# Will this change to a Trainium2 kernel pass its check?

The kernel runs 3 model parts in a row (swinl, vae, smol135) on the 8 cores of one Trainium2 chip. It is written with Tile and Bass and kept as a source tree under src/, which a build step joins into one file. The check builds it, runs it in the instruction-level simulator with the race detector on, and compares the outputs with a reference. The source before the change passes.

## The change

~~~diff
--- a/src/schedule.py
+++ b/src/schedule.py
@@ -140,19 +140,20 @@
     total = {r: sum(s.get(r, 0) for s in sent) for r in range(v_config.IN)}
     return lambda: settle(k, cc, gone, total, [key_board.whole(), value_board.whole()])
 GAPS = dict(
-    projected=(2, 0),
+    projected=(0, 1),
     selected=(0, 0),
-    turned=(2, 0),
-    queued=(2, 0),
-    scored=(1, 0),
+    turned=(0, 2),
+    queued=(0, 0),
+    scored=(3, 0),
     raised=(1, 0),
     weighted=(0, 0),
-    valued=(0, 4),
-    sent=(4, 3),
-    summed=(4, 0),
-    added=(3, 0),
-    hidden=(1, 2),
-    parted=(6, 0),
+    valued=(2, 0),
+    mixed=(0, 4),
+    sent=(5, 0),
+    summed=(0, 0),
+    added=(1, 0),
+    hidden=(3, 0),
+    parted=(11, 0),
 )
 def smol(k, settle_positions):
     work = Filler({name: pieces for name, (pieces, _) in GAPS.items()})
@@ -160,7 +161,7 @@
     def gap(name):
         work.gap(name)
         if count := GAPS[name][1]:
-            consts.warm(k, k.ps("v_pTp").bitcast(F32), count)
+            consts.warm(k, k.ps("v_s1")[:], count)
     every = own.tray(k).whole()
     with block(k, [k.sb("m_mixes")[:], k.sb("m_parts")[:], every], 2 + len(own.SENDERS)) as cc:
         mixes_landed, parts_landed, *rows_landed = cc.sems
@@ -178,6 +179,7 @@
         m_attend.mix(k, cc, mixes_landed)
         k.step("m_mlp")
         m_qkv.tokens(k)
+        gap("mixed")
         gap("sent")
         k.nc.scalar.preload_act_table_set("silu_and_others")
         m_mlp.project(k, gap)
--- a/src/vae/own.py
+++ b/src/vae/own.py
@@ -31,7 +31,7 @@
     score = [each(lambda k, j, i=i: _products(k, i, j), range(2)) for i in range(2)]
     low, soft = each(_maximum, range(2)), each(_weights, range(2))
     scale, turned = each(_scale, range(2)), each(_turn, range(2))
-    out = [*score[0], *score[1], low[0], soft[0], low[1], soft[1], scale[0], turned[0], scale[1], turned[1]]
+    out = [*score[0], low[0], soft[0], *score[1], low[1], soft[1], scale[0], turned[0], scale[1], turned[1]]
     out += each(_sums, range(KT)) + each(_mix, range(KT))
     return out + each(_project, range(KT)) + each(_rows, range(2))
 def _halves(k, i):
~~~

## Review

The diff alters the GAPS counts, the target tile of the warm call, and the piece order in src/vae/own.py. What do smol and its gap calls look like in src/schedule.py, and which steps run between them?

~~~text
$ cat -n src/schedule.py | sed -n '138,215p'
138	    s_store.store(k, rows)
139	    settle_rows()
140	    total = {r: sum(s.get(r, 0) for s in sent) for r in range(v_config.IN)}
141	    return lambda: settle(k, cc, gone, total, [key_board.whole(), value_board.whole()])
142	GAPS = dict(
143	    projected=(2, 0),
144	    selected=(0, 0),
145	    turned=(2, 0),
146	    queued=(2, 0),
147	    scored=(1, 0),
148	    raised=(1, 0),
149	    weighted=(0, 0),
150	    valued=(0, 4),
151	    sent=(4, 3),
152	    summed=(4, 0),
153	    added=(3, 0),
154	    hidden=(1, 2),
155	    parted=(6, 0),
156	)
157	def smol(k, settle_positions):
158	    work = Filler({name: pieces for name, (pieces, _) in GAPS.items()})
159	    work.add(*own.pieces(k))
160	    def gap(name):
161	        work.gap(name)
162	        if count := GAPS[name][1]:
163	            consts.warm(k, k.ps("v_pTp").bitcast(F32), count)
164	    every = own.tray(k).whole()
165	    with block(k, [k.sb("m_mixes")[:], k.sb("m_parts")[:], every], 2 + len(own.SENDERS)) as cc:
166	        mixes_landed, parts_landed, *rows_landed = cc.sems
167	        k.step("m_in")
168	        cache.pad_scores(k)
169	        m_qkv.run(k, gap)
170	        k.step("m_attn")
171	        m_attend.scores(k, gap)
172	        m_attend.turn_weights(k)
173	        m_attend.shares(k)
174	        gap("weighted")
175	        m_attend.values(k)
176	        gap("valued")
177	        m_attend.spread_shares(k)
178	        m_attend.mix(k, cc, mixes_landed)
179	        k.step("m_mlp")
180	        m_qkv.tokens(k)
181	        gap("sent")
182	        k.nc.scalar.preload_act_table_set("silu_and_others")
183	        m_mlp.project(k, gap)
184	        m_mlp.hidden(k, gap)
185	        m_mlp.down(k, cc, parts_landed)
186	        settle_positions()
187	        gap("parted")
188	        assert not work.pieces
189	        own.send(k, cc, rows_landed)
190	    own.store(k)
191	    m_mlp.finish(k)
192	def run(tc, ins, outs):
193	    arena = Arena(STEPS, all_buffers())
194	    with ExitStack() as stack:
195	        arena.open(tc, stack)
196	        s_qkv.blank_keys(tc.nc, arena.sbuf("s_k"))
197	        k = Kit(tc, ins, outs, arena)
198	        stream = Stream(k, ins["swinl_b_o"].rearrange("(a c) -> a c", a=1)[:, 0:32])
199	        with tc.manual_schedule():
200	            prepare(k, stream)
201	            swinl(k, stream)
202	            smol(k, vae(k, stream))
~~~

smol takes its pieces from own.pieces, hands them out by GAPS, asserts at line 188 that no piece is left, and warms into v_pTp at line 163. The second file of the diff holds the pieces: which tiles does each one write and read, and how many pieces are there?

~~~text
$ cat -n src/vae/own.py | sed -n '1,80p'
1	from src.common.base import ALU, BF, FN
2	from src.common.exchange import Board, Tray, copies_at, post, to_root_apart
3	from src.common.products import accumulate, channels
4	from src.common.softmax import low, weights
5	from src.common.turns import turn, turn_tiles
6	from src.vae import qkv
7	from src.vae.config import CH, IN, KT, LAST, N, ROWS, TILE, TILES
8	from src.vae.plan import COLS
9	FULL = 512
10	def _keys(row):
11	    return row.rearrange("(p f) -> p f", p=128)
12	def _values(row):
13	    return row.rearrange("(i p c) -> p i c", i=2, p=TILE)
14	def boards(k):
15	    return Board(k, "keys", 128 * KT * N, IN, BF), Board(k, "values", N * CH, IN, BF)
16	def stage_keys(k, board):
17	    post(k, board, _keys, k.sb("v_k")[:].rearrange("p t n -> p (t n)"))
18	def stage_values(k, board):
19	    post(k, board, _values, k.sb("v_v")[:])
20	def fetch_keys(k, board):
21	    copies_at(k, range(IN), [(k.sb("v_ks")[:].rearrange("p r t n -> p r (t n)"), board.whole().rearrange("r (p f) -> p r f", p=128))])
22	def fetch_values(k, board):
23	    rows = board.whole().rearrange("r (n c) -> (r n) c", c=CH)[:ROWS].rearrange("(j p) c -> p j c", p=128)
24	    half = TILES // 2
25	    copies_at(k, range(IN), [(k.sb("v_vs")[:, part], rows[:, part]) for part in (slice(0, half), slice(half, TILES))])
26	def queries(k):
27	    for o in range(KT):
28	        qkv.own_queries(k, o, k.ps(f"v_vp{o % 2}")[:, :N])
29	def pieces(k):
30	    each = lambda work, items: [lambda x=x: work(k, x) for x in items]
31	    score = [each(lambda k, j, i=i: _products(k, i, j), range(2)) for i in range(2)]
32	    low, soft = each(_maximum, range(2)), each(_weights, range(2))
33	    scale, turned = each(_scale, range(2)), each(_turn, range(2))
34	    out = [*score[0], *score[1], low[0], soft[0], low[1], soft[1], scale[0], turned[0], scale[1], turned[1]]
35	    out += each(_sums, range(KT)) + each(_mix, range(KT))
36	    return out + each(_project, range(KT)) + each(_rows, range(2))
37	def _halves(k, i):
38	    rest = ROWS - FULL
39	    return k.ps("v_s2" if i else "v_s0")[:TILE], k.ps("v_s1")[:TILE, i * rest : (i + 1) * rest]
40	def _products(k, i, j):
41	    full = FULL // N
42	    cut = FULL - full * N
43	    parts = [(slice(0, full), slice(0, N)), (slice(full, full + 1), slice(0, cut))]
44	    if j:
45	        parts = [(slice(full, full + 1), slice(cut, N)), (slice(IN - 1, IN), slice(0, LAST))]
46	    at, out = 0, _halves(k, i)[j]
47	    for cores, rows in parts:
48	        keys = lambda t: k.sb("v_ks")[:, cores, t, rows]
49	        shape = keys(0).shape
50	        acc = out[:, at : at + shape[1] * shape[2]].rearrange("p (r f) -> p r f", f=shape[2])
51	        accumulate(k, acc, [(k.sb("v_q")[:, t, i * TILE : (i + 1) * TILE], keys(t)) for t in range(KT)])
52	        at += shape[1] * shape[2]
53	def _maximum(k, i):
54	    soft = k.sb("v_soft")[:, i]
55	    for j, part in enumerate(_halves(k, i)):
56	        low(k, soft[:, j : j + 1], part)
57	    k.nc.vector.tensor_tensor(out=soft[:, 0:1], in0=soft[:, 0:1], in1=soft[:, 1:2], op=ALU.min)
58	def _weights(k, i):
59	    p, soft = k.sb("v_p")[:, i], k.sb("v_soft")[:, i]
60	    for j, part in enumerate(_halves(k, i)):
61	        out = p[:, j * FULL : j * FULL + part.shape[1]]
62	        weights(k, out, part, soft[:, 0:1], soft[:, j + 1 : j + 2])
63	def _scale(k, i):
64	    nc, p, total = k.nc, k.sb("v_p")[:, i], k.sb("v_soft")[:, i, 1:3]
65	    nc.vector.tensor_add(out=total[:, 0:1], in0=total[:, 0:1], in1=total[:, 1:2])
66	    nc.vector.reciprocal(out=total[:, 0:1], in_=total[:, 0:1])
67	    nc.vector.tensor_scalar(out=p, in0=p, scalar1=total[:, 0:1], scalar2=None, op0=ALU.mult)
68	def _turn(k, i):
69	    acc = k.ps("v_pTp")[:, : TILES * TILE].rearrange("p (j q) -> p j q", q=TILE)
70	    turn_tiles(k, lambda j: acc[:, j, :], k.sb("v_p")[:, i])
71	    k.nc.vector.tensor_copy(out=k.sb("v_pT")[:, :, i * TILE : (i + 1) * TILE], in_=acc)
72	def _place(k, bank, part):
73	    return k.ps(f"v_s{bank % 3}")[:, part * N : (part + 1) * N]
74	def _sum(k, o):
75	    return _place(k, o, o // 3)
76	def _projected(k, o):
77	    return _place(k, o + 1, 2 - o // 3)
78	def _sums(k, o):
79	    vs, pT = k.sb("v_vs"), k.sb("v_pT")
80	    accumulate(k, _sum(k, o), [(vs[:, j, o * 128 : (o + 1) * 128], pT[:, j, :]) for j in range(TILES)])
~~~

The diff of src/schedule.py shows the warm call now aimed at v_s1 in place of v_pTp, under a Filler that counts pieces. Where are v_s1, v_pTp, warm and Filler defined and used over the whole of src/?

~~~text
$ grep -rnE 'v_s[01]|v_pTp|def warm|warm\(|class Filler|gap\(|v_s\{|"v_s' src
src/swinl/proj.py:31:    busy = lambda count: warm(k, k.ps("s_warm2")[:], count)
src/swinl/norm.py:15:        warm(k, k.ps("s_warm")[:], 1)
src/swinl/norm.py:19:    warm(k, k.ps("s_warm")[:], 9)
src/vae/norm.py:15:    mean, square, spread = raw[..., 1], k.sb("v_square")[:].rearrange("p (t c e) -> p t c e", t=KT, c=2), raw[..., 2]
src/vae/norm.py:24:    nc, total, acc = k.nc, k.sb("v_sum"), k.ps("v_mean")
src/vae/norm.py:50:    nc, send, recv = k.nc, k.sb("v_send1"), k.sb("v_recv1")
src/vae/norm.py:70:    send, recv = k.sb("v_send2"), k.sb("v_recv2")
src/vae/norm.py:77:    send, recv = k.sb("v_send3"), k.sb("v_recv3")
src/vae/tail.py:16:    nc, s, p, out = k.nc, k.ps("v_st")[:TAIL, :N], k.sb("v_pt"), k.sb("v_part")
src/vae/tail.py:25:    pTp = k.ps("v_st")[:, 256 : 256 + TAIL].bitcast(BF).rearrange("p (i n) -> p i n", i=2)
src/vae/tail.py:33:    nc, parts, share, diag = k.nc, k.sb("v_parts"), k.sb("v_share"), k.sb("v_diag")
src/vae/plan.py:12:        sb("v_square", [PARTS, KT * 4], "v_gn1", "v_gn3", F32),
src/vae/plan.py:13:        sb("v_send1", [PARTS, STATS + 8], "v_gn1", "v_conv1", F32),
src/vae/plan.py:15:        sb("v_send2", [PARTS, STATS], "v_conv1", "v_conv1", F32),
src/vae/plan.py:17:        sb("v_send3", [PARTS, STATS + tail], "v_conv2", "v_gn3", F32),
src/vae/plan.py:19:        sb("v_sum", [PARTS, 2 * KT], "v_gn1", "v_gn3", F32),
src/vae/plan.py:45:        sb("v_share", [TAIL, 4, IN], "v_tail", "v_tail", F32),
src/vae/plan.py:50:        ps("v_st", [TILE, 512], "v_tail", "v_tail"),
src/vae/plan.py:61:        sb("v_soft", [TILE, 2, 3], "m_in", "m_mlp", F32),
src/vae/plan.py:67:        *[ps(f"v_s{i}", [PARTS, 512], "m_in", "m_mlp", at=i + i // 2) for i in range(3)],
src/vae/plan.py:68:        ps("v_pTp", [PARTS, 1024], "m_attn", "m_mlp", BF, at=2),
src/vae/conv.py:39:    send = k.sb("v_send3")
src/vae/own.py:39:    return k.ps("v_s2" if i else "v_s0")[:TILE], k.ps("v_s1")[:TILE, i * rest : (i + 1) * rest]
src/vae/own.py:54:    soft = k.sb("v_soft")[:, i]
src/vae/own.py:59:    p, soft = k.sb("v_p")[:, i], k.sb("v_soft")[:, i]
src/vae/own.py:64:    nc, p, total = k.nc, k.sb("v_p")[:, i], k.sb("v_soft")[:, i, 1:3]
src/vae/own.py:69:    acc = k.ps("v_pTp")[:, : TILES * TILE].rearrange("p (j q) -> p j q", q=TILE)
src/vae/own.py:73:    return k.ps(f"v_s{bank % 3}")[:, part * N : (part + 1) * N]
src/vae/own.py:89:    acc = (k.ps("v_pTp")[:TILE], k.ps("v_s0")[:TILE].bitcast(BF))[i][:, :CH]
src/schedule.py:43:    consts.warm(k, k.ps("s_warm")[:], 10)
src/schedule.py:81:        consts.warm(k, k.ps("v_warm")[:], count)
src/schedule.py:90:    stream.behind(k.sb("v_send1"))
src/schedule.py:98:    stream.behind(k.sb("v_send2"))
src/schedule.py:108:    stream.behind(k.sb("v_send3"))
src/schedule.py:160:    def gap(name):
src/schedule.py:161:        work.gap(name)
src/schedule.py:163:            consts.warm(k, k.ps("v_pTp").bitcast(F32), count)
src/schedule.py:174:        gap("weighted")
src/schedule.py:176:        gap("valued")
src/schedule.py:181:        gap("sent")
(53 lines in all)
~~~

v_s1 holds the second halves of both score rows (own.py line 39) and later sums (line 73); the new warm target is that tile, at plan.py line 67. How many columns and rows does the warm helper write, and with which start flags?

~~~text
$ cat -n src/common/consts.py | sed -n '1,60p'
1	from concourse import bass
2	from src.common.arena import sb
3	from src.common.base import ALU, F32, PARTS
4	def plan(first, last):
5	    return [
6	        sb("eye", [PARTS, PARTS], first, last),
7	        sb("eye32", [PARTS, PARTS], first, last, F32),
8	        sb("minus_eye", [PARTS, PARTS], first, last),
9	        sb("ones", [PARTS, PARTS], first, last),
10	        sb("group_mean", [PARTS, PARTS], first, last, F32),
11	        sb("minus_half", [PARTS, 16], first, last, F32),
12	        sb("edge", [PARTS, 4], first, last, F32),
13	    ]
14	def band(nc, out, width, low, high, fill):
15	    n = out.shape[1]
16	    nc.gpsimd.affine_select(out=out, in_=out, pattern=[[-width, n]], compare_op=ALU.is_ge, fill=fill, base=-low, channel_multiplier=1)
17	    nc.gpsimd.affine_select(out=out, in_=out, pattern=[[width, n]], compare_op=ALU.is_ge, fill=fill, base=high, channel_multiplier=-1)
18	def build(k):
19	    nc = k.nc
20	    eye, eye32, ones = k.sb("eye"), k.sb("eye32"), k.sb("ones")
21	    nc.gpsimd.memset(ones[:], 1.0)
22	    nc.gpsimd.memset(k.sb("minus_half")[:], -0.5)
23	    nc.gpsimd.memset(eye32[:], 1.0)
24	    band(nc, eye32[:], 1, 0, 0, 0.0)
25	    nc.vector.tensor_copy(out=eye[:], in_=eye32[:])
26	    nc.vector.tensor_scalar(out=k.sb("minus_eye")[:], in0=eye[:], scalar1=-1.0, scalar2=None, op0=ALU.mult)
27	def build_group_mean(k, width, cores):
28	    nc, g = k.nc, k.sb("group_mean")
29	    groups = PARTS // width
30	    nc.gpsimd.memset(g[:], 1.0 / (width * cores))
31	    view = g[:].rearrange("p (g w) -> p g w", w=width)
32	    for pattern, base, mult in (([[-width, groups], [0, width]], 0, 1), ([[width, groups], [0, width]], width - 1, -1)):
33	        nc.gpsimd.affine_select(out=view, in_=view, pattern=pattern, compare_op=ALU.is_ge, fill=0.0, base=base, channel_multiplier=mult)
34	def build_edge(k, table):
35	    k.nc.sync.dma_start(out=k.sb("edge")[:], in_=table[bass.ds(k.pid, 1), :].to_broadcast([PARTS, table.shape[1]]))
36	def warm(k, acc, count):
37	    ones, (n, width) = k.sb("ones"), acc.shape
38	    wide = ones[:, 0:1].to_broadcast([PARTS, width])
39	    for _ in range(count):
40	        k.nc.tensor.matmul(acc, lhsT=ones[:, :n], rhs=wide, start=True, stop=True)
~~~

The listing from the same grep broke off at 40 of 53 lines, so Filler and the gap calls inside m_qkv, m_attend and m_mlp were not shown. Where do the gap names of the diff stand over the whole of src/, and how does Filler count its pieces?

~~~text
$ grep -rnE '[^_]gap\(|class Filler|Filler|self\.pieces|pieces\.pop|pieces\[|def add\(|self\.counts?' src
src/schedule.py:7:from src.common.filler import Filler
src/schedule.py:78:    keys = Filler()
src/schedule.py:158:    work = Filler({name: pieces for name, (pieces, _) in GAPS.items()})
src/schedule.py:160:    def gap(name):
src/schedule.py:161:        work.gap(name)
src/schedule.py:174:        gap("weighted")
src/schedule.py:176:        gap("valued")
src/schedule.py:181:        gap("sent")
src/schedule.py:187:        gap("parted")
src/common/filler.py:1:class Filler:
src/common/filler.py:3:        self.pieces, self.gaps = [], dict(gaps or {})
src/common/filler.py:4:    def add(self, *pieces):
src/common/filler.py:5:        self.pieces += pieces
src/common/filler.py:7:        for _ in range(min(count, len(self.pieces))):
src/common/filler.py:8:            self.pieces.pop(0)()
src/common/filler.py:9:    def gap(self, name):
src/common/filler.py:12:        self.run(len(self.pieces))
src/common/stream.py:11:        self.k, self.count, self.source = k, 0, source
src/common/stream.py:21:        k, landed = self.k, self.ring[self.count % RING]
src/common/stream.py:22:        self.count += 1
src/common/signal.py:3:        self.sem, self.count = k.tc.alloc_semaphore(name), 0
src/common/signal.py:6:        self.count += 1
src/common/signal.py:10:        return self.sem, self.count
src/common/exchange.py:55:        self.name, self.count = name, count
src/common/exchange.py:62:        pairs = [[r for r in (q, q + 1) if r < self.count] for q in range(0, self.count, 2)]
src/smol/mlp.py:16:    gap("summed")
src/smol/mlp.py:22:    gap("added")
src/smol/mlp.py:34:    gap("hidden")
src/smol/attend.py:20:    gap("scored")
src/smol/attend.py:22:    gap("raised")
src/smol/qkv.py:28:    gap("projected")
src/smol/qkv.py:44:    gap("selected")
src/smol/qkv.py:51:    gap("turned")
src/smol/qkv.py:59:    gap("queued")
~~~

The grep placed v_s0, v_s1 and v_s2 at plan.py line 67 with at=i + i // 2, and v_pTp at line 68 with at=2. Who else lies in those PSUM banks from m_in to m_mlp?

~~~text
$ cat -n src/vae/plan.py | sed -n '40,80p'
40	        sb("v_keymask", [1, N], "s_begin", "v_tail"),
41	        sb("v_pt", [TAIL, N], "v_tail", "v_tail"),
42	        sb("v_ptT", [TILE, 2, TAIL], "v_tail", "v_tail"),
43	        sb("v_part", [TAIL, CH // 2 + 2], "v_tail", "v_tail", F32),
44	        sb("v_parts", [TAIL, 8, CH // 2 + 2], "s_begin", "v_tail", F32),
45	        sb("v_share", [TAIL, 4, IN], "v_tail", "v_tail", F32),
46	        sb("v_diag", [TAIL, IN, TAIL], "v_tail", "v_tail"),
47	        sb("v_mixt", [PARTS, KT, TAIL], "v_tail", "v_tail"),
48	        sb("v_yt", [PARTS, KT, TAIL], "v_tail", "m_mlp"),
49	        ps("v_qtp", [PARTS, 3, KT, TAIL], "v_gn3", "v_tail"),
50	        ps("v_st", [TILE, 512], "v_tail", "v_tail"),
51	        ps("v_ot", [TAIL, CH], "v_tail", "v_tail"),
52	    ]
53	def own_plan():
54	    return [
55	        sb("v_q", [PARTS, KT, N], "v_tail", "m_mlp"),
56	        sb("v_k", [PARTS, KT, N], "v_gn3", "m_mlp"),
57	        sb("v_v", [TILE, 2, CH], "v_gn3", "m_mlp"),
58	        sb("v_ks", [PARTS, IN, KT, N], "v_gn1", "m_mlp"),
59	        sb("v_vs", [PARTS, TILES, CH], "v_conv1", "m_mlp"),
60	        sb("v_p", [TILE, 2, ROWS], "m_in", "m_mlp"),
61	        sb("v_soft", [TILE, 2, 3], "m_in", "m_mlp", F32),
62	        sb("v_pT", [PARTS, TILES, N], "m_in", "m_mlp"),
63	        sb("v_mixT", [PARTS, KT, N], "m_in", "m_mlp"),
64	        sb("v_yT", [PARTS, KT, N], "m_in", "m_mlp"),
65	        sb("v_all", [TILE, IN, 2, CH], "m_pre", "m_mlp"),
66	        sb("v_y", [TILE, 2, CH], "m_pre", "m_mlp"),
67	        *[ps(f"v_s{i}", [PARTS, 512], "m_in", "m_mlp", at=i + i // 2) for i in range(3)],
68	        ps("v_pTp", [PARTS, 1024], "m_attn", "m_mlp", BF, at=2),
69	    ]
70	def plan():
71	    out = COLS.plan("s_begin", "v_gn1", "m_mlp")
72	    out += [sb(f"v_wc{i}", [PARTS, 3, KT, CH], "s_mlp", f"v_conv{i}") for i in (1, 2)]
73	    out += [sb(f"v_w{n}", [PARTS, KT, CH], "s_mlp", dict(k="v_gn3", v="v_tail").get(n, "m_mlp")) for n in "qkvo"]
74	    out += [sb("v_h3", [PARTS, KT, N], "v_gn3", "m_mlp"), *[ps(f"v_kp{i}", [PARTS, 512], "v_gn3", "v_gn3") for i in range(2)], *[ps(f"v_vp{i}", [PARTS, CH], "v_tail", "v_tail") for i in range(2)]]
75	    return out + norm_plan() + conv_plan() + tail_plan() + own_plan()
76	def small_loads(k):
77	    rows = [[k.ins["vae_b_c1c"].rearrange("(a c) -> a c", a=1), k.ins["vae_time"][0:1, :]], [k.ins["vae_b_c2c"].rearrange("(a c) -> a c", a=1)]]
78	    out = [Load(f"v_brows{i}", [(k.sb(f"v_brows{i}")[j : j + 1], src) for j, src in enumerate(of)]) for i, of in enumerate(rows, 1)]
79	    return COLS.loads(k) + out
80	def _tall(src):
~~~

The warm helper writes its whole target with start=True (consts.py lines 36 to 40), so mixed would write all 512 columns of v_s1; plan.py lines 67 and 68 place the tiles, but no other tenant was shown. Hazards: scores of v_s1 overwritten while unread, an early read, a leftover piece at the assert, a shared bank, an engine order. Does Filler pop in list order with the GAPS count?

~~~text
$ cat -n src/common/filler.py | sed -n '1,12p'
1	class Filler:
2	    def __init__(self, gaps=None):
3	        self.pieces, self.gaps = [], dict(gaps or {})
4	    def add(self, *pieces):
5	        self.pieces += pieces
6	    def run(self, count):
7	        for _ in range(min(count, len(self.pieces))):
8	            self.pieces.pop(0)()
9	    def gap(self, name):
10	        self.run(self.gaps.pop(name))
11	    def drain(self):
12	        self.run(len(self.pieces))
~~~

The gap grep placed scored and raised at attend.py lines 20 and 22, while schedule.py calls values, spread_shares and mix around valued and mixed. Does anything in attend.py read v_s1 or run own pieces between score piece four and the new warm, and are the two gaps called once?

~~~text
$ cat -n src/smol/attend.py | sed -n '1,80p'
1	from src.common.base import ALU, AX, FN
2	from src.common.exchange import spread
3	from src.common.products import side_by_side
4	from src.common.softmax import low, weights
5	from src.common.turns import turn_tiles
6	from src.smol.config import COLS, DH, G, HALVES, KV, NEW, SEQ, class_tiles, row
7	def scores(k, gap):
8	    nc, s, q, kT = k.nc, k.ps("m_s"), k.sb("m_q"), k.sb("m_kT")
9	    flat = s[:].rearrange("p j c -> p (j c)")
10	    last, pairs = SEQ * KV - 1, range(SEQ * KV)
11	    for c0 in (0, 512):
12	        ends = [(half, j0, min(n * 128, c0 + 512)) for half, (j0, n) in enumerate(HALVES)]
13	        out = lambda half, c1: flat[64 * half : 64 * half + 64, c0:c1]
14	        keys = lambda i, j0, c1: kT[:, i, j0 * 128 + c0 : j0 * 128 + c1]
15	        side_by_side(k, [(out(half, c1), [(q[:, i, :], keys(i, j0, c1)) for i in pairs]) for half, j0, c1 in ends])
16	    for i in range(SEQ * KV):
17	        nc.tensor.matmul(flat[96:128, NEW : NEW + 1], lhsT=q[DH:, i, 32:], rhs=k.sb("m_knew")[DH:, i : i + 1], start=i == 0, stop=i == last)
18	    m, p = k.sb("m_max"), k.sb("m_p")
19	    low(k, m[:, 0:1], flat[:, 0:COLS])
20	    gap("scored")
21	    weights(k, p[:], flat[:, 0:COLS], m[:, 0:1], m[:, 1:2])
22	    gap("raised")
23	def turn_weights(k):
24	    nc, acc = k.nc, k.ps("m_pTp")
25	    turn_tiles(k, lambda j: acc[:, j, :], k.sb("m_p")[:])
26	    nc.vector.tensor_copy(out=k.sb("m_pT")[:], in_=acc[:])
27	def values(k):
28	    nc, pT, acc, v = k.nc, k.sb("m_pT"), k.ps("m_s")[:, 0, : SEQ * KV * DH], k.sb("m_v")
29	    out = acc.rearrange("p (i e) -> p i e", e=DH)
30	    for j in range(max(n for _, n in HALVES)):
31	        for c in range(4):
32	            parts, tiles = slice(32 * c, 32 * c + 32), class_tiles(c)
33	            if j < len(tiles):
34	                stop = j == len(tiles) - 1 and c < 3
35	                nc.tensor.matmul(out[parts], lhsT=pT[:, j, parts], rhs=v[:, :, tiles[j], :], start=j == 0, stop=stop)
36	    nc.tensor.matmul(acc[96:128, :], lhsT=pT[:, NEW // 128, 96:128], rhs=k.sb("m_vnew")[:], start=False, stop=True)
37	    nc.scalar.copy(out=k.sb("m_pv")[:], in_=acc)
38	def shares(k):
39	    nc, m, side, acc, one = k.nc, k.sb("m_max"), k.sb("m_side"), k.ps("m_few")[0:1, 0:256].rearrange("a (i c) -> a i c", i=2), k.sb("eye32")
40	    for i in range(2):
41	        nc.tensor.transpose(acc[:, i, :], m[:, i : i + 1], one[:])
42	    nc.vector.tensor_copy(out=side[:, 0:2, :], in_=acc)
43	    neg, total, d, w, wl = (side[:, i, :].rearrange("a (g r) -> a g r", g=4) for i in range(5))
44	    small = side[:, 5, :]
45	    across = lambda a: a.rearrange("a g r -> a r g")
46	    nc.vector.tensor_reduce(out=small[:, 0:32], in_=across(neg), axis=AX.X, op=ALU.min)
47	    nc.vector.tensor_tensor(out=d, in0=small[:, 0:32].unsqueeze(1).to_broadcast([1, 4, 32]), in1=neg, op=ALU.subtract)
48	    nc.scalar.activation(out=w, in_=d, func=FN.Exp)
49	    nc.vector.tensor_tensor(out=wl, in0=w, in1=total, op=ALU.mult)
50	    nc.vector.tensor_reduce(out=small[:, 32:64], in_=across(wl), axis=AX.X, op=ALU.add)
51	    nc.vector.reciprocal(out=small[:, 64:96], in_=small[:, 32:64])
52	    nc.vector.tensor_tensor(out=d, in0=w, in1=small[:, 64:96].unsqueeze(1).to_broadcast([1, 4, 32]), op=ALU.mult)
53	def spread_shares(k):
54	    nc, back = k.nc, k.ps("m_few")[:, 256:257]
55	    nc.tensor.matmul(back, lhsT=k.sb("m_side")[:, 2, :], rhs=k.sb("eye32")[0:1, 0:1], start=True, stop=True)
56	    nc.vector.tensor_scalar(out=k.sb("m_weight")[:], in0=k.sb("m_stack")[:], scalar1=back, scalar2=None, op0=ALU.mult)
57	def mix(k, cc, landed):
58	    nc, acc, pv, w, out = k.nc, k.ps("m_few")[:, 288 : 288 + 2 * SEQ * G].rearrange("p (b s g) -> p b s g", b=SEQ, s=2), k.sb("m_pv"), k.sb("m_weight"), k.sb("m_mix")
59	    for h in range(KV):
60	        lo, s = (h % 2) * DH, h // 2
61	        for b in range(SEQ):
62	            at = (b * KV + h) * DH
63	            nc.tensor.matmul(acc[lo : lo + DH, b, s, :], lhsT=pv[:, at : at + DH], rhs=w[:, row(h, b) : row(h, b) + G], start=True, stop=True)
64	    nc.vector.tensor_copy(out=out[:, :, 0], in_=acc[:, :, 0])
65	    nc.vector.tensor_copy(out=out[:DH, :, 1], in_=acc[:DH, :, 1])
66	    spread(cc, landed, k.sb("m_mixes")[:], out[:].rearrange("p b s g -> p (b s g)"))
~~~

The gap grep placed projected, selected, turned and queued at qkv.py lines 28, 44, 51 and 59. Are those called once, outside of loops, and does tokens, which runs before mixed, touch a gap or a tile of the own attention?

~~~text
$ cat -n src/smol/qkv.py | sed -n '10,75p'
10	    xg, sq, ss, rms = k.sb("m_xg"), k.sb("m_sq"), k.ps("m_small")[:TOK, 0:1], k.sb("m_rms")
11	    gain = COLS.cols(k, "smol135_g_a", 5)
12	    nc.vector.tensor_tensor(out=sq[:], in0=x[:], in1=x[:], op=ALU.mult)
13	    nc.vector.tensor_tensor(out=xg[:, 0:4, :], in0=x[:], in1=gain[:, 0:4].unsqueeze(2).to_broadcast([128, 4, TOK]), op=ALU.mult)
14	    nc.vector.tensor_scalar(out=xg[:64, 4, :], in0=x[:64, 0, :], scalar1=gain[:64, 4:5], scalar2=None, op0=ALU.mult)
15	    for t, n in ROW_PARTS:
16	        nc.tensor.matmul(ss, lhsT=sq[:n, t % 4, :], rhs=k.sb("ones")[:n, 0:1], start=t == 0, stop=t == 4)
17	    nc.vector.tensor_scalar(out=rms[:, 0:1], in0=ss, scalar1=1.0 / CH, scalar2=EPS, op0=ALU.mult, op1=ALU.add)
18	    log_root(k, rms[:, 1:2], rms[:, 0:1])
19	    qkv, w, width = k.sb("m_qkv"), k.sb("m_wqkv"), QKV // 4
20	    piece = lambda p: k.ps(f"m_qkvp{p // 2}")[32 * p : 32 * p + TOK, :width]
21	    cols = [slice(p * width, (p + 1) * width) for p in range(4)]
22	    side_by_side(k, [(piece(p), [(xg[:n, t, :], w[:n, t, cols[p]]) for t, n in ROW_PARTS]) for p in range(4)])
23	    for p in range(4):
24	        if p < 2:
25	            nc.scalar.activation(out=qkv[:, cols[p]], in_=piece(p), func=FN.Copy, scale=rms[:, 1:2])
26	        else:
27	            nc.vector.tensor_scalar(out=qkv[:, cols[p]], in0=piece(p), scalar1=rms[:, 1:2], scalar2=None, op0=ALU.mult)
28	    gap("projected")
29	    own_tokens(k, qkv, gap)
30	def tokens(k):
31	    x, acc, out = k.sb("v_yt"), k.ps("m_turn2")[:TOK, 512:], k.sb("m_x")
32	    for t in range(4):
33	        turn(k, acc[:, t * 128 : (t + 1) * 128], x[:, t, :])
34	    k.nc.scalar.copy(out=out[:, 0:512], in_=acc)
35	    k.nc.scalar.copy(out=out[:, 512:576], in_=acc[:, 0:64])
36	def own_tokens(k, qkv, gap):
37	    nc, sel, own, rot = k.nc, k.sb("m_sel"), k.sb("m_own"), k.sb("m_rot")
38	    heads = HEADS + KV
39	    small = k.ps("m_small")
40	    acc, turned = (small[:DH, at : at + heads * SEQ].rearrange("p (h b) -> p h b", b=SEQ) for at in (16, 64))
41	    new = small[0:1, 128 : 128 + SEQ * KV * DH]
42	    for i in range(heads):
43	        nc.tensor.matmul(acc[:, i, :], lhsT=qkv[:, i * DH : (i + 1) * DH], rhs=sel[:], start=True, stop=True)
44	    gap("selected")
45	    nc.vector.tensor_copy(out=own[:], in_=acc)
46	    for i, part in enumerate((slice(0, HEADS), slice(HEADS, heads))):
47	        nc.tensor.matmul(turned[:, part, :], lhsT=rot[:, i, :], rhs=own[:, part, :], start=True, stop=True)
48	    for b in range(SEQ):
49	        nc.tensor.matmul(new[:, b * KV * DH : (b + 1) * KV * DH], lhsT=sel[:, b : b + 1], rhs=qkv[:, heads * DH :], start=True, stop=True)
50	    nc.scalar.copy(out=k.sb("m_vnew")[0:1, :], in_=new)
51	    gap("turned")
52	    for half in range(2):
53	        parts = slice(half * DH, (half + 1) * DH)
54	        view = k.sb("m_q")[parts]
55	        blocks = bass.AP(view.tensor, view.offset + 32 * half, [list(view.ap[0]), [64 * KV + G, SEQ], [64 + SEQ * G, KV], [1, G]])
56	        nc.vector.tensor_copy(out=blocks, in_=turned[:, 0:HEADS, :].rearrange("p (h g) b -> p b h g", h=KV))
57	    out = k.sb("m_knew")[DH:].rearrange("p (b h) -> p b h", b=SEQ)
58	    nc.vector.tensor_copy(out=out, in_=turned[:, HEADS:heads, :].rearrange("p h b -> p b h"))
59	    gap("queued")
~~~

plan.py line 67 puts v_s1 at 1 and v_s0 at 0, v_s2 at 3. Which other PSUM tiles are planned over src/, with which steps and places, and what value has KT, which sets the number of pieces?

~~~text
$ grep -rnE '[^a-z.]ps\(f?"m_|^KT|KT =|KT, |^N =|^LAST|^ROWS|^IN =|TILES =|^CH' src
src/swinl/proj.py:5:from src.swinl.config import EPS, GROUPS, KT, TILE
src/swinl/norm.py:5:from src.swinl.config import CH, EPS, KT, ROW_TILES
src/swinl/norm.py:7:LAST = len(ROW_TILES) - 1
src/swinl/config.py:1:ROWS, CH, HEADS, DH, WIN, HID = 1280, 768, 24, 32, 320, 3072
src/swinl/config.py:7:KT = CH // 128
src/swinl/config.py:10:ROW_TILES = ((0, 128), (128, 128), (256, 64))
src/swinl/mlp.py:4:from src.swinl.config import HT, KT, OWN, PIECE, TILE
src/swinl/plan.py:6:from src.swinl.config import CG, CH, CM, GROUPS, HANKEL, HANKEL_FIRST, HID, HT, KT, OWN, PER, PIECE, ROW_TILES, TILE, WIN
src/swinl/plan.py:28:        sb("s_hT", [PARTS, KT, WIN], "s_norm", "s_qkv"),
src/swinl/plan.py:29:        *[sb(f"s_w{n}", [PARTS, KT, CM], "s_begin", "s_qkv") for n in "qkv"],
src/swinl/plan.py:52:        sb("s_h2", [PARTS, KT, OWN], "s_swap", "s_mlp"),
src/swinl/plan.py:53:        *[sb(f"s_wup{i}", [PARTS, KT, PIECE * 128], "s_begin", "s_mlp") for i in range(HT // PIECE)],
src/swinl/plan.py:67:        ps("s_yturn", [TILE, KT, PARTS], "v_gn1", "v_gn1", BF),
src/swinl/store.py:4:from src.swinl.config import CH, KT, OWN, TILE
src/swinl/qkv.py:3:from src.swinl.config import CG, DH, GROUPS, KT, PER, ROW_TILES, SCALE, WIN
src/vae/norm.py:5:from src.vae.config import EPS, HALO, IN, KT, LAST, N, PART, STATS
src/vae/norm.py:14:    out = packet[:, :STATS].rearrange("p (s t c e) -> p s t c e", s=2, t=KT, c=2)
src/vae/norm.py:15:    mean, square, spread = raw[..., 1], k.sb("v_square")[:].rearrange("p (t c e) -> p t c e", t=KT, c=2), raw[..., 2]
src/vae/config.py:1:ROWS, CH, GROUPS = 768, 512, 32
src/vae/config.py:3:N = 160
src/vae/config.py:5:TILES = ROWS // 128
src/vae/config.py:6:IN = 5
src/vae/config.py:7:LAST = ROWS - (IN - 1) * N
src/vae/config.py:8:KT = CH // 128
src/vae/tail.py:7:from src.vae.config import CH, IN, KT, LAST, LOWEST, N, TAIL, TILE
src/vae/tail.py:46:    wide = lambda cols: cols.unsqueeze(2).to_broadcast([128, KT, TAIL])
src/vae/tail.py:58:    bias = COLS.cols(k, "vae_b_o", KT).unsqueeze(2).to_broadcast([128, KT, TAIL])
src/vae/plan.py:5:from src.vae.config import CH, HALO, IN, KT, N, ROWS, STATS, TAIL, TILE, TILES
src/vae/plan.py:11:        sb("v_bn", [PARTS, KT, 2, 6], "v_gn1", "v_gn3", F32),
src/vae/plan.py:26:        sb("v_x", [PARTS, KT, N + 2 * HALO], "s_mlp", "v_conv2"),
src/vae/plan.py:30:        sb("v_y1", [PARTS, KT, N + 2], "v_conv1", "v_conv2", F32),
src/vae/plan.py:32:        sb("v_x3", [PARTS, KT, N], "v_conv2", "m_mlp", F32),
src/vae/plan.py:36:        sb("v_h3t", [PARTS, KT, TAIL], "v_gn3", "v_tail"),
src/vae/plan.py:37:        sb("v_qt", [PARTS, KT, TAIL], "v_gn3", "v_tail"),
src/vae/plan.py:38:        sb("v_xbt", [PARTS, KT, TAIL], "v_tail", "v_tail", F32),
src/vae/plan.py:47:        sb("v_mixt", [PARTS, KT, TAIL], "v_tail", "v_tail"),
src/vae/plan.py:48:        sb("v_yt", [PARTS, KT, TAIL], "v_tail", "m_mlp"),
src/vae/plan.py:49:        ps("v_qtp", [PARTS, 3, KT, TAIL], "v_gn3", "v_tail"),
src/vae/plan.py:55:        sb("v_q", [PARTS, KT, N], "v_tail", "m_mlp"),
src/vae/plan.py:56:        sb("v_k", [PARTS, KT, N], "v_gn3", "m_mlp"),
(70 lines in all)
~~~

own.py line 4 takes low and weights from src/common/softmax.py, and these read the score halves at lines 56 and 62. What do they read from PSUM and could an overwritten half change the maximum and the weights?

~~~text
$ cat -n src/common/softmax.py | sed -n '1,30p'
1	from src.common.base import ALU, AX, FN
2	def low(k, out, scores):
3	    k.nc.vector.tensor_reduce(out=out, in_=scores, axis=AX.X, op=ALU.max, negate=True)
4	def weights(k, out, scores, minus_max, total):
5	    k.nc.scalar.activation(out=out, in_=scores, func=FN.Exp, bias=minus_max, accum_out=total)
6	def part_weights(k, out, minus_max, lowest):
7	    k.nc.scalar.activation(out=out, in_=minus_max, func=FN.Exp, bias=lowest, scale=-1.0)
~~~

KT is CH // 128 with CH 512, Filler pops in order, and softmax.py lines 3 and 5 read the scores straight from PSUM; the cut grep did not show the other PSUM tenants. Which PSUM tiles with a name in m_ are planned in src/smol, at which places and steps, beside v_s1 at place 1?

~~~text
$ grep -rnE '[^.]ps\(|at=' src/smol
src/smol/plan.py:59:        *[ps(f"m_kTp{i}", [PARTS, 4, 128], "v_gn1", "m_pre", BF) for i in range(2)],
src/smol/plan.py:60:        *[ps(f"m_qkvp{i}", [PARTS, 512], "m_in", "m_in") for i in range(2)],
src/smol/plan.py:61:        ps("m_small", [PARTS, 512], "m_in", "m_in"),
src/smol/plan.py:62:        ps("m_s", [PARTS, 2, 512], "m_in", "m_attn", at=6),
src/smol/plan.py:63:        ps("m_pTp", [PARTS, 6, 128], "m_attn", "m_attn", BF),
src/smol/plan.py:64:        ps("m_few", [PARTS, 512], "m_attn", "m_attn"),
src/smol/plan.py:65:        ps("m_o", [64, 2, 512], "m_mlp", "m_mlp"),
src/smol/plan.py:66:        ps("m_turn2", [PARTS, 1024], "m_mlp", "m_mlp", BF),
src/smol/plan.py:67:        ps("m_mid2", [PARTS, 512], "m_mlp", "m_mlp"),
~~~

The src/smol grep answered in part: m_s is pinned at=6 and the other m_ tiles of m_in, m_attn and m_mlp carry no place. How arena.py allots them was not shown, so an earlier tenant of place 1 stays open. The overwrite at mixed is settled by schedule.py, qkv.py, attend.py, own.py, filler.py, consts.py and softmax.py. Does the check report wrong values?

## Verdict

1. The change aims the fillers' warm matmuls at v_s1 instead of v_pTp, adds a gap mixed with four, moves GAPS counts and puts low[0], soft[0] before score[1].
2. Piece total: KT = 512 // 128 = 4, so 4+2+2+4+4+4+4+2 = 26; new gaps 3+1+2+5+1+3+11 = 26. The assert at schedule.py line 188 holds.
3. The warms at projected (1) and turned (2) come before any piece; the first pieces run at scored, so no own score exists yet.
4. scored runs both products of row half 0 and low[0]; raised runs soft[0]. Its part of v_s1 is read in program order before later writes.
5. valued runs both products of half 1. By own.py line 39 its second part is v_s1[:80, 256:512] (ROWS - FULL = 768 - 512 = 256). low[1] and soft[1] come only at sent.
6. Between them, mixed warms four times. consts.py lines 36-40 write ones times ones over 128 partitions, start=True, over all 512 columns: every score there becomes 128. Formerly the warm wrote v_pTp, at=2, apart from the scores.
7. low[1] and soft[1] (softmax.py lines 3, 5) then read 128, giving finite but wrong weights. Ordering does not help: the overwrite comes first in the program, and a dependency wait would only preserve that.
8. Open: arena placement of earlier tenants at place 1, and Tile's tracking; both weighed as unlikely to fire before the wrong values.

Forecast: wrong values.

## The check

~~~text
tile_stack_swinl_vae_smol135.py: 38 modules, 1884 lines
Relative error of output 0 in the simulator: 4.282e-03
Relative error of output 1 in the simulator: 1.062e-01
Relative error of output 2 in the simulator: 5.682e-03
E   AssertionError: relative error 1.061700e-01 > 2e-2 in output 1
E   assert 0.1061700209508611 < 0.02
1 failed
~~~

## Finding the cause

Output 1 misses the reference by 1.062e-01 while outputs 0 and 2 pass, which fits the half of v_s1 overwritten at mixed. v_s0 is a candidate target, since soft[0] has read it before mixed. How does the arena place PSUM tiles, so that place 0 is held by v_s0 alone from m_in on?

~~~text
$ cat -n src/common/arena.py | sed -n '1,80p'
1	from math import prod
2	from src.common.base import BF, F32, size_of
3	SBUF_BYTES = 204 * 1024
4	BANK_BYTES = 2048
5	BANKS = 8
6	class Buf:
7	    space, unit = "sbuf", 64
8	    def __init__(self, name, shape, dtype, first, last):
9	        self.name, self.shape, self.dtype, self.first, self.last = name, list(shape), dtype, first, last
10	        self.units = -(-prod(self.shape[1:]) * size_of(dtype) // self.unit)
11	class Bank(Buf):
12	    space, unit = "psum", BANK_BYTES
13	    def __init__(self, name, shape, dtype, first, last, at=None):
14	        super().__init__(name, shape, dtype, first, last)
15	        self.at = at
16	def first_fit(bufs, span, limit):
17	    placed = []
18	    hand = [b for b in bufs if getattr(b, "at", None) is not None]
19	    rest = sorted((b for b in bufs if b not in hand), key=lambda b: -b.units * (1 + span(b)[1] - span(b)[0]))
20	    start = {}
21	    for b in hand + rest:
22	        lo, hi = span(b)
23	        busy = sorted((s, s + n) for s, n, l, h in placed if l <= hi and lo <= h)
24	        at = getattr(b, "at", None)
25	        if at is None:
26	            at = 0
27	            for s, e in busy:
28	                if s - at >= b.units:
29	                    break
30	                at = max(at, e)
31	        assert at + b.units <= limit, f"{b.name}: no room ({at + b.units} of {limit} units)"
32	        placed.append((at, b.units, lo, hi))
33	        start[b.name] = at
34	    return start
35	class Arena:
36	    def __init__(self, steps, bufs):
37	        self.order, self.now = {s: i for i, s in enumerate(steps)}, 0
38	        span = self.span
39	        self.bufs = {b.name: b for b in bufs}
40	        assert len(self.bufs) == len(bufs), [b.name for b in bufs if self.bufs[b.name] is not b]
41	        sb = [b for b in bufs if b.space == "sbuf"]
42	        self.start = first_fit(sb, span, SBUF_BYTES // Buf.unit)
43	        self.start |= first_fit([b for b in bufs if b.space == "psum"], span, BANKS)
44	        self.high = max(self.start[b.name] + b.units for b in sb) * Buf.unit
45	        self.tiles, self.pools = {}, {}
46	    def span(self, b):
47	        return self.order[b.first], self.order[b.last]
48	    def step(self, name):
49	        assert self.order[name] >= self.now, name
50	        self.now = self.order[name]
51	    def open(self, tc, stack):
52	        self.pools["sbuf"] = stack.enter_context(tc.sbuf_pool(name="arena", bufs=1))
53	        self.pools["psum"] = stack.enter_context(tc.psum_pool(name="banks", bufs=1))
54	    def _tile(self, name, space):
55	        b = self.bufs[name]
56	        first, last = self.span(b)
57	        assert b.space == space and first <= self.now <= last, f"{name} in step {list(self.order)[self.now]}"
58	        if name not in self.tiles:
59	            at = self.start[name] * b.unit
60	            self.tiles[name] = self.pools[space].tile(b.shape, b.dtype, name=name, offset=at)
61	        return self.tiles[name]
62	    def sbuf(self, name):
63	        return self._tile(name, "sbuf")
64	    def psum(self, name):
65	        return self._tile(name, "psum")
66	def sb(name, shape, first, last, dtype=BF):
67	    return Buf(name, shape, dtype, first, last)
68	def ps(name, shape, first, last, dtype=F32, at=None):
69	    return Bank(name, shape, dtype, first, last, at)
~~~

The first part of own.py ended at line 80, and the grep showed line 89 using v_s0 again. Which later pieces write v_s0, and does each start by overwriting what the warm matmuls would leave there?

~~~text
$ cat -n src/vae/own.py | sed -n '72,110p'
72	def _place(k, bank, part):
73	    return k.ps(f"v_s{bank % 3}")[:, part * N : (part + 1) * N]
74	def _sum(k, o):
75	    return _place(k, o, o // 3)
76	def _projected(k, o):
77	    return _place(k, o + 1, 2 - o // 3)
78	def _sums(k, o):
79	    vs, pT = k.sb("v_vs"), k.sb("v_pT")
80	    accumulate(k, _sum(k, o), [(vs[:, j, o * 128 : (o + 1) * 128], pT[:, j, :]) for j in range(TILES)])
81	def _mix(k, o):
82	    k.nc.scalar.activation(out=k.sb("v_mixT")[:, o, :], in_=_sum(k, o), func=FN.Identity, bias=COLS.col(k, "vae_b_v", o))
83	def _project(k, o):
84	    acc, bias = _projected(k, o), COLS.col(k, "vae_b_o", o)
85	    accumulate(k, acc, channels(k.sb("v_wo"), o, k.sb("v_mixT")))
86	    x, y = k.sb("v_x3")[:, o, :], k.sb("v_yT")[:, o, :]
87	    k.nc.vector.scalar_tensor_tensor(out=y, in0=acc, scalar=bias, in1=x, op0=ALU.add, op1=ALU.add)
88	def _rows(k, i):
89	    acc = (k.ps("v_pTp")[:TILE], k.ps("v_s0")[:TILE].bitcast(BF))[i][:, :CH]
90	    for t in range(KT):
91	        turn(k, acc[:, t * 128 : (t + 1) * 128], k.sb("v_yT")[:, t, i * TILE : (i + 1) * TILE])
92	    copy = k.nc.vector.tensor_copy if i else k.nc.scalar.copy
93	    copy(out=k.sb("v_y")[:, i, :], in_=acc)
94	SENDERS = range(1, IN)
95	def tray(k):
96	    return Tray("vae_rows", k.sb("v_y"), k.sb("v_all"))
97	def send(k, cc, landed):
98	    to_root_apart(k, cc, landed, tray(k), SENDERS)
99	def store(k):
100	    out, copies, every = k.outs[1], [], tray(k)
101	    for r in range(IN - 1):
102	        rows = out[r * N : (r + 1) * N, :].rearrange("(i p) c -> p i c", i=2)
103	        copies.append((rows, every.slot(r) if r else every.own()))
104	    for i, n in ((0, TILE), (1, LAST - TILE)):
105	        at = (IN - 1) * N + i * TILE
106	        copies.append((out[at : at + n, :], every.slot(IN - 1)[:n, i]))
107	    copies_at(k, [0], copies)
~~~

The sums and projections go through accumulate, imported at own.py line 3. Does accumulate in src/common/products.py set the start flag on its first matmul, so that leftover warm values in v_s0 are discarded?

~~~text
$ grep -rnE 'def |start' src/common/products.py
1:def accumulate(k, out, parts, start=True, stop=True, **flags):
3:        first, last = start and i == 0, stop and i == len(parts) - 1
4:        done = k.nc.tensor.matmul(out, lhsT=left, rhs=right, start=first, stop=last, **flags)
6:def channels(w, o, h):
8:def rows(h, which, w):
10:def side_by_side(k, sums):
14:            k.nc.tensor.matmul(out, lhsT=left, rhs=right, start=i == 0, stop=i == len(parts) - 1)
~~~

Every later write of v_s0 in own.py goes through accumulate, whose first matmul sets start (products.py line 3), or through turn at line 91; arena.py lines 16 to 33 fit a tile without a place around the tiles already placed in overlapping steps, while a tile with at= is checked only against the bank limit (line 31). Does warming v_s0 instead restore output 1?

The check names output 1, the one that own.store writes (own.py line 100), with relative error 1.062e-01. In src/schedule.py the changed gap warms k.ps("v_s1")[:] instead of v_pTp. By the new GAPS, scored and raised run score[0], low[0], soft[0]; valued runs both pieces of score[1], whose second part is v_s1[:80, 256:512] (own.py line 39). The new gap mixed then runs no piece and four warm matmuls (consts.py lines 36 to 40), which write 128 over all 512 columns of v_s1. low[1] and soft[1] come only at sent and read that 128 as scores. v_s0 holds only scores of row half 0, which soft[0] has already read at raised, and is next written by the sums with start set.

~~~diff
--- a/src/schedule.py
+++ b/src/schedule.py
@@ -161,7 +161,7 @@
     def gap(name):
         work.gap(name)
         if count := GAPS[name][1]:
-            consts.warm(k, k.ps("v_s1")[:], count)
+            consts.warm(k, k.ps("v_s0")[:], count)
     every = own.tray(k).whole()
     with block(k, [k.sb("m_mixes")[:], k.sb("m_parts")[:], every], 2 + len(own.SENDERS)) as cc:
         mixes_landed, parts_landed, *rows_landed = cc.sems
~~~

The check passes: the build accepts the kernel, no race is reported, and output 1 falls back from 1.062e-01 to under the 2e-2 limit, likely near 5e-3. Outputs 0 and 2 stay at about 4.282e-03 and 5.682e-03, since the warm matmuls feed neither.

~~~text
tile_stack_swinl_vae_smol135.py: 38 modules, 1884 lines
Relative error of output 0 in the simulator: 4.282e-03
Relative error of output 1 in the simulator: 4.728e-03
Relative error of output 2 in the simulator: 5.682e-03
1 passed
~~~

## Why

In src/schedule.py the changed GAPS let valued run both pieces of score[1], whose second part lies in v_s1[:80, 256:512] (src/vae/own.py line 39). The new gap mixed then runs no piece, and its four warm matmuls write 128 over all of v_s1. The pieces low[1] and soft[1] run at sent, so they read 128 in place of those scores. The check gave an error of 1.062e-01 in output 1. With v_s0 as the target, whose scores soft[0] had read at raised, it passed at 4.728e-03. That patch also moved the warms at projected and turned, but by the listings no score piece had run before those. In these versions, warming a tile that held unread scores gave wrong values, while warming v_pTp or v_s0 with nothing unread there passed.

Read before the verdict: src/schedule.py:138-215, src/vae/own.py:1-80, src/common/consts.py:1-60, src/vae/plan.py:40-80, src/common/filler.py:1-12, src/smol/attend.py:1-80, src/smol/qkv.py:10-75, src/common/softmax.py:1-30.
